# Will this change to a Trainium2 kernel pass its check?

The kernel runs 3 model parts in a row (granite350, mixerl, yuan) on the 8 cores of one Trainium2 chip. It is written with Tile and Bass and kept as a source tree under src/, which a build step joins into one file. The check builds it, runs it in the instruction-level simulator with the race detector on, and compares the outputs with a reference. The source before the change passes.

## The change

~~~diff
--- a/src/granite350/attention.py
+++ b/src/granite350/attention.py
@@ -1,23 +1,13 @@
 from src.common import transpose, warm
 from src.common.types import ACT, BF
 from src.granite350 import keys, probs, query, scores
-class State:
-    def __init__(self):
-        self.ready, self.vx_ready, self.packs = {}, 0, 0
-        self.max_done, self.rows_done, self.exp_done, self.values_done = {}, {}, {}, {}
-        self.normed, self.bank_free, self.mix_ready = {}, {}, {}
 def run(S, nc, k):
-    m, c, ar = k.g, k.consts, k.arena
-    k.attn = st = State()
-    for q, mark in enumerate(keys.turn(S, nc, k, 0, 4)):
-        st.ready[q] = [mark]
-    warm.keep(S, nc, k, 6, 6)
+    m, c, ar, st = k.g, k.consts, k.arena, k.attn
+    st.ready[0] = st.ready[1] = []
     st.vx_ready = keys.values(S, nc, k)
     for t, zeros in zip(scores.ORDER, (0, 5, 3, 4)):
         scores.unit(S, nc, k, 0, t)
         warm.keep(S, nc, k, 6, zeros)
-    for q in range(2):
-        S.pe.wait(*st.ready[q][0])
     scores.rows(S, nc, k, 0)
     nothing = lambda: None
     for kv in range(4):
--- a/src/granite350/front.py
+++ b/src/granite350/front.py
@@ -17,7 +17,7 @@
     S.leave(S.dve, c.zeros, m.vx, m.qT, m.kT)
     S.pe.wait(S.pool, ident)
     S.pe.wait(S.dve, zeros)
-    warm.beat(S, nc, k, 5, 16)
+    warm.beat(S, nc, k, 5, 18)
 def run(S, nc, k):
     m, c, ar = k.g, k.consts, k.arena
     mask = c.build_mask(S, nc, k.pid_pool)
@@ -33,23 +33,20 @@
         gain = k.g_a[:, 4 * h : 4 * h + 4].unsqueeze(2).broadcast_to((128, 4, 128))
         src = out[:, 0:512].rearrange("p (k t) -> p k t", k=4)
         flipped.append(S.dve.mark(nc.vector.tensor_tensor(m.hT[:, 4 * h : 4 * h + 4, :], src, gain, op=ALU.mult)))
-    warm.keep(S, nc, k, 5, 3)
-    c.turn_masks(S, nc, ar.bank(4), mask)
     w = k.stream.tiles["w_k"]
     for h in range(2):
         S.pe.wait(S.dve, flipped[h])
         done = accumulate(S, nc, ar.bank(2)[:, 0:256], [(m.hT[:, i, :], w[:, i, :]) for i in range(4 * h, 4 * h + 4)], first=h == 0, last=h == 1)
-    warm.keep(S, nc, k, 5, 10)
+    warm.keep(S, nc, k, 5, 20)
     S.dve.wait(S.pe, done)
     S.dve.wait(S.pool, r1)
     a, b = m.rope_a[:, 0:256], m.rope_b[:, 0:256]
     S.dve.settle(rope.products(nc, k, ar.bank(2)[:, 0:256], a, b))
-    S.leave(S.dve, m.hT, c.gains[0], c.cols, c.mask, c.zeros, *ar.pairs[0:3])
     S.dve.mark(rope.combine(nc.vector, m.kr[:], a, b))
     S.leave(S.dve, m.kr)
-    S.dve.mark(nc.vector.memset(k.b_c16[:], 0.0))
+    c.turn_masks(S, nc, ar.bank(4), mask)
     S.leave(S.pe, m.x, m.hT, w, c.ident, c.maskT, c.zeros, *ar.pairs[0:3])
-    S.leave(S.dve, m.rope_a, m.rope_b, k.b_c16, m.small, k.cos, k.sin)
+    S.leave(S.dve, m.hT, m.rope_a, m.rope_b, m.small, c.gains[0], c.cols, c.mask, k.cos, k.sin, *ar.pairs[0:3])
     S.leave(S.act, m.x, m.junk0, m.small)
     S.leave(S.pool, c.half, c.tri, c.maskT, m.small)
 
--- a/src/granite350/order.py
+++ b/src/granite350/order.py
@@ -7,12 +7,12 @@
     rows = (nc.sync, c.raw, k.sems["rows"], list(c.row_loads()))
     own = [(nc.sync, tile, k.sems[n], [(tile[:], src[:].unsqueeze(0).broadcast_to((128, 128)))]) for n, (tile, src) in k.rows.items()]
     rows_to_all = dict(repeat="R (j i) f -> S (i R) j f", sizes={"i": 16})
-    k.stream.batch(gains[0], "w_k")
+    k.pid_sp = nc.sync.partition_id()
+    x, cos, sin = (front.own_rows(k, n, t) for n, t in (("x", g.x), ("cos", k.cos), ("sin", k.sin)))
+    k.stream.batch(gains[0], x, "w_k", cos, sin, "w_v")
     with k.beats.section("granite_consts") as S:
         front.constants(S, nc, k)
-    k.pid_sp, k.pid_pool = nc.sync.partition_id(), nc.gpsimd.partition_id()
-    x, cos, sin = (front.own_rows(k, n, t) for n, t in (("x", g.x), ("cos", k.cos), ("sin", k.sin)))
-    k.stream.batch(x, cos, sin, "w_v")
+    k.pid_pool = nc.gpsimd.partition_id()
     with k.beats.section("granite_front") as S:
         front.run(S, nc, k)
     ex.send(g.kall[:], g.kr[:], **rows_to_all)
--- a/src/granite350/query.py
+++ b/src/granite350/query.py
@@ -1,24 +1,37 @@
 from src.common import transpose, warm
 from src.common.matmul import accumulate
 from src.common.types import ACT, BF
-from src.granite350 import rope
+from src.granite350 import keys, rope
+class State:
+    def __init__(self):
+        self.ready, self.vx_ready, self.packs = {}, [], 0
+        self.max_done, self.rows_done, self.exp_done, self.values_done = {}, {}, {}, {}
+        self.normed, self.bank_free, self.mix_ready = {}, {}, {}
 def run(S, nc, k):
-    m, ar = k.g, k.arena
+    m, c, ar = k.g, k.consts, k.arena
+    k.attn = st = State()
     S.pool.settle(nc.gpsimd.memset(m.kT[64:65], 1.0))
     S.leave(S.pool, m.kT)
-    S.dve.wait(S.pe, project(S, nc, k, 0, 0))
-    warm.keep(S, nc, k, 5, 4)
-    w_v = k.stream.tiles["w_v"]
-    S.act.wait(S.pe, accumulate(S, nc, ar.bank(3)[:, 0:256], [(m.hT[:, i, :], w_v[:, i, :]) for i in range(8)]))
-    S.act.mark(nc.scalar.activation(m.v[:], ar.bank(3)[:, 0:256], ACT.Copy, scale=k.r1))
+    w_q, w_v = (k.stream.tiles[n] for n in ("w_q0", "w_v"))
+    rotated = []
+    for kv in range(2):
+        cols = slice(256 * kv, 256 * kv + 256)
+        S.dve.wait(S.pe, accumulate(S, nc, ar.bank(kv)[:, 0:256], [(m.hT[:, i, :], w_q[:, i, cols]) for i in range(8)]))
+        a, b = m.rope_a[:, cols], m.rope_b[:, cols]
+        S.dve.settle(rope.products(nc, k, ar.bank(kv)[:, 0:256], a, b))
+        rotated.append((S.dve, S.dve.mark(rope.combine(nc.vector, m.qr[:, cols], a, b))))
+    warm.keep(S, nc, k, 2, 4)
+    st.ready[0] = [turn(S, nc, k, 0, 6, rotated[0])]
+    for q, mark in enumerate(keys.turn(S, nc, k, 0, 4)):
+        st.ready.setdefault(q, []).append(mark)
+    S.act.wait(S.pe, accumulate(S, nc, ar.bank(5)[:, 0:256], [(m.hT[:, i, :], w_v[:, i, :]) for i in range(8)]))
+    S.act.mark(nc.scalar.activation(m.v[:], ar.bank(5)[:, 0:256], ACT.Copy, scale=k.r1))
     S.leave(S.act, m.v)
-    S.dve.settle(products(nc, k, 0, 0))
-    ready = (S.dve, S.dve.mark(combine(nc.vector, k, 0)))
-    for kv in range(2):
-        turn(S, nc, k, kv, 6 + kv, ready)
-    S.leave(S.pe, m.hT, m.qr, k.consts.ident, k.consts.zeros, *ar.pairs, k.stream.tiles["w_q0"], w_v)
-    S.leave(S.dve, m.rope_a, m.rope_b, m.qr, m.qT, m.small, k.cos, k.sin, ar.pairs[0], ar.pairs[3])
-    S.leave(S.act, m.qT, m.small, ar.pairs[1], ar.pairs[3])
+    st.ready[1].append(turn(S, nc, k, 1, 7, rotated[1]))
+    S.act.mark(nc.scalar.copy(m.junk0[0:1, 0:2], c.ident[0:1, 0:2]))
+    S.leave(S.pe, m.hT, m.qr, m.kall, c.ident, c.zeros, *ar.pairs, w_q, w_v)
+    S.leave(S.dve, m.rope_a, m.rope_b, m.qr, m.qT, m.kT, m.small, k.cos, k.sin, ar.pairs[0], *ar.pairs[2:4])
+    S.leave(S.act, m.qT, m.kT, m.small, m.junk0, *ar.pairs[2:4])
 def second(S, nc, k, bank):
     S.dve.wait(S.pe, project(S, nc, k, 1, bank))
     emptied = S.dve, S.dve.mark(products(nc, k, 1, bank))
~~~

## Review

The diff moves keys.turn and the State class from src/granite350/attention.py into src/granite350/query.py, and moves batches and partition_id reads in src/granite350/order.py. What order of sections, batches and sends does the unchanged src/granite350/order.py show around the hunk?

~~~text
$ cat -n src/granite350/order.py | sed -n '1,70p'
1	from src.granite350 import attention, front, mixout, mlp, query
2	from src.results import blank
3	from src.yuan import fold
4	def run(k):
5	    nc, g, c, ex = k.nc, k.g, k.consts, k.ex
6	    gains = [(eng, c.gains[i], k.sems[n], list(c.gain_loads(2 * i, 2 * i + 2))) for i, (eng, n) in enumerate(((nc.scalar, "gains"), (nc.sync, "late")))]
7	    rows = (nc.sync, c.raw, k.sems["rows"], list(c.row_loads()))
8	    own = [(nc.sync, tile, k.sems[n], [(tile[:], src[:].unsqueeze(0).broadcast_to((128, 128)))]) for n, (tile, src) in k.rows.items()]
9	    rows_to_all = dict(repeat="R (j i) f -> S (i R) j f", sizes={"i": 16})
10	    k.stream.batch(gains[0], "w_k")
11	    with k.beats.section("granite_consts") as S:
12	        front.constants(S, nc, k)
13	    k.pid_sp, k.pid_pool = nc.sync.partition_id(), nc.gpsimd.partition_id()
14	    x, cos, sin = (front.own_rows(k, n, t) for n, t in (("x", g.x), ("cos", k.cos), ("sin", k.sin)))
15	    k.stream.batch(x, cos, sin, "w_v")
16	    with k.beats.section("granite_front") as S:
17	        front.run(S, nc, k)
18	    ex.send(g.kall[:], g.kr[:], **rows_to_all)
19	    with k.beats.section("granite_query") as S:
20	        query.run(S, nc, k)
21	    ex.send(g.vall[:], g.v[:], **rows_to_all)
22	    k.stream.batch("w_q1", sent=(g.kr, g.v))
23	    k.stream.batch("w_o1", gains[1], rows, *own, "y_in1", behind=(g.kall, g.vall))
24	    with k.beats.section("granite_own") as S:
25	        attention.run(S, nc, k)
26	        mixout.run(S, nc, k)
27	        mlp.own(S, nc, k)
28	    ex.pair(g.xr[:], g.xo[:])
29	    k.stream.batch("y_in4", behind=(g.xr,), sent=(g.xo,))
30	    with k.beats.section("blank") as S:
31	        blank(S, nc, k)
32	    with k.beats.section("granite_other") as S:
33	        mlp.carry(k)
34	        S.act.wait(S.dve, c.turn_rows(S, nc, k.arena.bank(3)))
35	        mlp.hidden(S, nc, k, 1, lambda: fold.run(S, nc, k, (0, 1)))
36	        mlp.down(S, nc, k, lambda: fold.run(S, nc, k, (2, 3)))
37	    k.stream.batch("y_in7")
38	    ex.pair(g.got[:], g.part[:])
39	    with k.beats.section("granite_output") as S:
40	        mlp.output(S, nc, k)
~~~

Order.py lines 18-25 show kr sent into kall before granite_query and v sent into vall after it, with granite_own behind both; how a send is received is not shown there. Keys.turn now runs in granite_query. Which lines of src/ define section, leave, wait, mark and settle?

~~~text
$ grep -rnE 'def (section|leave|wait|mark|settle|send|pair|batch|turn_masks|own_rows|values|turn|keep|beat|unit|rows|products|combine|build_mask|project|Arena|bank)\b|class ' src
src/common/warm.py:1:def keep(S, nc, k, bank, count):
src/common/warm.py:4:def beat(S, nc, k, bank, count):
src/common/section.py:1:class Line:
src/common/section.py:4:    def mark(self, inst):
src/common/section.py:8:    def settle(self, inst):
src/common/section.py:11:    def wait(self, line, n):
src/common/section.py:15:class Section:
src/common/section.py:29:    def leave(self, line, *tensors):
src/common/section.py:32:class Beats:
src/common/section.py:36:    def section(self, name):
src/common/arena.py:9:class Arena:
src/common/arena.py:29:    def bank(self, i):
src/common/arena.py:31:class Region:
src/common/stream.py:4:class Stream:
src/common/stream.py:11:    def batch(self, *items, behind=(), sent=()):
src/common/consts.py:3:class Consts:
src/common/consts.py:38:    def build_mask(self, S, nc, pid):
src/common/consts.py:48:    def turn_masks(self, S, nc, bank, mask):
src/common/exchange.py:4:class Exchange:
src/common/exchange.py:8:    def send(self, out, src, **pattern):
src/common/exchange.py:18:    def pair(self, out, src):
src/granite350/query.py:27:def project(S, nc, k, n, bank):
src/granite350/query.py:30:def products(nc, k, n, bank):
src/granite350/query.py:33:def combine(eng, k, n):
src/granite350/query.py:36:def turn(S, nc, k, kv, bank, ready):
src/granite350/front.py:7:def own_rows(k, name, tile):
src/granite350/rope.py:2:def products(nc, k, psum, a, b):
src/granite350/rope.py:10:def combine(eng, out, a, b):
src/granite350/plan.py:43:    def rows(name, h, cols=slice(0, 1024)):
src/granite350/attention.py:4:class State:
src/granite350/attention.py:38:def project(S, nc, k):
src/granite350/attention.py:41:def turn(S, nc, k):
src/granite350/scores.py:3:def unit(S, nc, k, kv, t):
src/granite350/scores.py:20:def rows(S, nc, k, kv):
src/granite350/keys.py:3:def turn(S, nc, k, kp, bank):
src/granite350/keys.py:14:def values(S, nc, k):
src/build.py:43:class Module:
src/build.py:112:            self.edit(n.lineno, line.index(n.name.encode(), line.index(b"class " if isinstance(n, ast.ClassDef) else b"def ", n.col_offset) + 4), n.name, self.prefix + n.name)
src/yuan/norm.py:4:def turn(S, nc, k):
src/yuan/fold.py:11:def section(k, a, b):
~~~

The grep placed Line, Section and Beats in src/common/section.py and showed definitions only, not the waits themselves. The diff adds and moves leave and mark calls in granite_front and granite_query. How does Section turn mark, wait and leave into semaphore counts, and is anything cleared between sections?

~~~text
$ cat -n src/common/section.py | sed -n '1,60p'
1	class Line:
2	    def __init__(self, eng, sem):
3	        self.eng, self.sem, self.n, self.met = eng, sem, 0, {}
4	    def mark(self, inst):
5	        inst.then_inc(self.sem, 1)
6	        self.n += 1
7	        return self.n
8	    def settle(self, inst):
9	        self.wait(self, self.mark(inst))
10	        return self.n
11	    def wait(self, line, n):
12	        if n > self.met.get(line, 0):
13	            self.eng.wait_ge(line.sem, n)
14	            self.met[line] = n
15	class Section:
16	    def __init__(self, tc, sems, name):
17	        self.tc, self.name, self.done = tc, name, {}
18	        nc = tc.nc
19	        self.pe, self.act, self.dve, self.pool = (Line(e, s) for e, s in zip((nc.tensor, nc.scalar, nc.vector, nc.gpsimd), sems))
20	    def __enter__(self):
21	        self.body = self.tc.tile_critical(name=self.name, done=self.done)
22	        self.body.__enter__()
23	        return self
24	    def __exit__(self, *exc):
25	        for line in (self.pe, self.act, self.dve, self.pool):
26	            if line.n:
27	                self.done.setdefault((line.sem, line.n), [])
28	        return self.body.__exit__(*exc)
29	    def leave(self, line, *tensors):
30	        if line.n:
31	            self.done.setdefault((line.sem, line.n), []).extend(t[:] for t in tensors)
32	class Beats:
33	    def __init__(self, tc):
34	        self.tc, self.k = tc, 0
35	        self.sets = [[tc.alloc_semaphore(f"{e}{i}") for e in ("pe", "act", "dve", "pool")] for i in range(2)]
36	    def section(self, name):
37	        self.k += 1
38	        return Section(self.tc, self.sets[self.k % 2], name)
~~~

Section.py lines 24-31 show that leave ties tensors to the count reached so far, and lines 35-38 show two alternating semaphore sets; clearing is not in these lines. Which lines of the Tile library define tile_critical and its done counts?

~~~text
$ grep -rnE 'tile_critical|def critical|done=|done:' lib/concourse
(library or docs, not printed)
~~~

The diff rewrites most of run in src/granite350/query.py while keeping turn. Which engines write qT in turn, which bank does it use, and what marks does it return?

~~~text
$ cat -n src/granite350/query.py | sed -n '1,60p'
1	from src.common import transpose, warm
2	from src.common.matmul import accumulate
3	from src.common.types import ACT, BF
4	from src.granite350 import rope
5	def run(S, nc, k):
6	    m, ar = k.g, k.arena
7	    S.pool.settle(nc.gpsimd.memset(m.kT[64:65], 1.0))
8	    S.leave(S.pool, m.kT)
9	    S.dve.wait(S.pe, project(S, nc, k, 0, 0))
10	    warm.keep(S, nc, k, 5, 4)
11	    w_v = k.stream.tiles["w_v"]
12	    S.act.wait(S.pe, accumulate(S, nc, ar.bank(3)[:, 0:256], [(m.hT[:, i, :], w_v[:, i, :]) for i in range(8)]))
13	    S.act.mark(nc.scalar.activation(m.v[:], ar.bank(3)[:, 0:256], ACT.Copy, scale=k.r1))
14	    S.leave(S.act, m.v)
15	    S.dve.settle(products(nc, k, 0, 0))
16	    ready = (S.dve, S.dve.mark(combine(nc.vector, k, 0)))
17	    for kv in range(2):
18	        turn(S, nc, k, kv, 6 + kv, ready)
19	    S.leave(S.pe, m.hT, m.qr, k.consts.ident, k.consts.zeros, *ar.pairs, k.stream.tiles["w_q0"], w_v)
20	    S.leave(S.dve, m.rope_a, m.rope_b, m.qr, m.qT, m.small, k.cos, k.sin, ar.pairs[0], ar.pairs[3])
21	    S.leave(S.act, m.qT, m.small, ar.pairs[1], ar.pairs[3])
22	def second(S, nc, k, bank):
23	    S.dve.wait(S.pe, project(S, nc, k, 1, bank))
24	    emptied = S.dve, S.dve.mark(products(nc, k, 1, bank))
25	    S.pool.wait(*emptied)
26	    return emptied, (S.pool, S.pool.mark(combine(nc.gpsimd, k, 1)))
27	def project(S, nc, k, n, bank):
28	    wq = k.stream.tiles[f"w_q{n}"]
29	    return accumulate(S, nc, k.arena.bank(bank), [(k.g.hT[:, i, :], wq[:, i, :]) for i in range(8)])
30	def products(nc, k, n, bank):
31	    half = slice(512 * n, 512 * n + 512)
32	    return rope.products(nc, k, k.arena.bank(bank), k.g.rope_a[:, half], k.g.rope_b[:, half])
33	def combine(eng, k, n):
34	    half = slice(512 * n, 512 * n + 512)
35	    return rope.combine(eng, k.g.qr[:, half], k.g.rope_a[:, half], k.g.rope_b[:, half])
36	def turn(S, nc, k, kv, bank, ready):
37	    m, c = k.g, k.consts
38	    line, copy = ((S.act, nc.scalar.copy), (S.dve, nc.vector.tensor_copy))[kv % 2]
39	    bank = k.arena.bank(bank).bitcast(BF)
40	    S.pe.wait(*ready)
41	    srcs = [m.qr[:, 256 * kv + 64 * g : 256 * kv + 64 * g + 64] for g in range(4)]
42	    t = transpose.blocks(S, nc, c.ident, [bank[0:64, 128 * g : 128 * g + 128] for g in range(4)], srcs)
43	    line.wait(S.pe, t)
44	    src = bank[0:64, 0:512].rearrange("p (g j i) -> p g j i", g=4, i=16)
45	    return line, line.mark(copy(m.qT[0:64, kv].rearrange("p j g i -> p g j i"), src))
~~~

The library grep placed tile_critical at lib/concourse/tile_rust.pyi line 849 but did not show clearing; query.py lines 36-45 show ACT copying for kv 0 and DVE for kv 1, returning line and count. The diff's keys.turn call now feeds the same st.ready lists as turn. What do the lines of src/granite350/keys.py read, write and return?

~~~text
$ grep -rnE . src/granite350/keys.py
1:from src.common import transpose
2:from src.common.types import BF
3:def turn(S, nc, k, kp, bank):
4:    m, c = k.g, k.consts
5:    bank = k.arena.bank(bank).bitcast(BF)
6:    srcs = [m.kall[:, b, 128 * kp : 128 * kp + 128] for b in range(8)]
7:    t = transpose.blocks(S, nc, c.ident, [bank[:, 128 * b : 128 * b + 128] for b in range(8)], srcs)
8:    marks = []
9:    for q, (line, copy) in enumerate(((S.dve, nc.vector.tensor_copy), (S.act, nc.scalar.copy))):
10:        line.wait(S.pe, t)
11:        dst = m.kT[0:64, 2 * kp + q].rearrange("p b t -> p (b t)")
12:        marks.append((line, line.mark(copy(dst, bank[64 * q : 64 * q + 64, :]))))
13:    return marks
14:def values(S, nc, k):
15:    m, done = k.g, []
16:    for kp in range(2):
17:        src = m.vall[:, :, 128 * kp : 128 * kp + 128].rearrange("p j (k e) -> p j k e", k=2)
18:        done += [S.pool.mark(nc.gpsimd.tensor_copy(m.vx[:, :, 2 * kp : 2 * kp + 2, 0:64], src))] * 2
19:    S.leave(S.pool, m.vx, m.vall)
20:    return done
~~~

The definition grep placed unit and rows in src/granite350/scores.py at lines 3 and 20; query.py lines 36-45 showed turn's copies. The diff empties st.ready for both heads in granite_own and drops the PE wait before scores.rows. Which marks do unit and rows wait for, which banks do they write, and how do they read st.ready?

~~~text
$ cat -n src/granite350/scores.py | sed -n '1,50p'
1	from src.common.types import ALU, AX
2	ORDER = (3, 2, 1, 0)
3	def unit(S, nc, k, kv, t):
4	    m, c, st = k.g, k.consts, k.attn
5	    u, turn = 4 * kv + t, 4 * kv + ORDER.index(t)
6	    pair, n = k.arena.pairs[turn % 2], 256 * (t + 1)
7	    S.pe.wait(S.dve, st.max_done.get(turn - 2, 0))
8	    for mark in st.ready[kv]:
9	        S.pe.wait(*mark)
10	    lhsT = m.qT[:, kv, 2 * t : 2 * t + 2].rearrange("p j g i -> p (j g i)")
11	    keys = m.kT[:, kv].rearrange("p b t -> p (b t)")
12	    for a in range(0, n, 512):
13	        b = min(a + 512, n)
14	        nc.tensor.matmul(pair[:, a:b], lhsT=lhsT, rhs=keys[:, a:b], start=True, stop=b < n)
15	    diag = pair[:, 256 * t : n]
16	    last = nc.tensor.matmul(diag, lhsT=c.ident[:], rhs=c.mask[:].rearrange("p b t -> p (b t)"), start=False, stop=True)
17	    S.dve.wait(S.pe, S.pe.mark(last))
18	    inst = nc.vector.tensor_reduce(m.mrow[:, u : u + 1], pair[:, 0:n], axis=AX.X, op=ALU.max, negate=True)
19	    st.max_done[turn] = S.dve.mark(inst)
20	def rows(S, nc, k, kv):
21	    m, c, st = k.g, k.consts, k.attn
22	    out = k.arena.bank(6 + kv % 2)[0:1, :]
23	    S.pe.wait(*st.bank_free.get(kv, (S.dve, 0)))
24	    S.pe.wait(S.dve, st.max_done[4 * kv + 3])
25	    for t in range(4):
26	        u = 4 * kv + t
27	        last = nc.tensor.matmul(out[:, 128 * t : 128 * t + 128], lhsT=m.mrow[:, u : u + 1], rhs=c.ident[:], start=True, stop=True)
28	    S.act.wait(S.pe, S.pe.mark(last))
29	    st.rows_done[kv] = S.act.mark(nc.scalar.copy(m.qT[64:65, kv].rearrange("p j g i -> p (j g i)"), out))
~~~

The grep pointed to lib/concourse/tile_rust.pyi line 849 for tile_critical with its done argument; the clearing rule was not printed. The diff moves leave calls and adds a final ACT mark in granite_query. What does the documentation there say about tile_critical and the clearing of semaphores?

~~~text
$ cat -n lib/concourse/tile_rust.pyi | sed -n '849,926p'
(library or docs, not printed)
~~~

Lines 849-855 of the stub gave only tile_critical's signature, so the clearing rule stays open; keys.py lines 9-12 and scores.py lines 8-14 show kT written by DVE and ACT, read by PE. Open hazards: dropped b_c16 memset, junk0 reuse, kall placement, lost cross-section waits. Where does src/ place, write and read those names?

~~~text
$ grep -rnE 'b_c16|junk0|\bkall\b|c\.zeros|State\(|\bkT\b|\.ready\b' src
src/common/warm.py:8:    S.leave(S.pe, c.ident, c.zeros, k.arena.pairs[bank // 2])
src/common/arena.py:6:    x=2048, y0=2048, hT=2048, rope_a=4096, rope_b=4096, kr=512, v=512, qr=2048, vx=4160, kT=8192, qT=4096, p=4096,
src/setup.py:24:    k.b_c16 = region("b_c16", [128, 8], BF, 2)
src/setup.py:40:    buffers = [g.kall, g.vall, g.xr, g.got, m.xt, m.ht, m.x2full, *m.got, *m.y1, *y.got, y.y0, *y.y2]
src/granite350/query.py:7:    S.pool.settle(nc.gpsimd.memset(m.kT[64:65], 1.0))
src/granite350/query.py:8:    S.leave(S.pool, m.kT)
src/granite350/probs.py:27:        nc.tensor.matmul(bank[:, at : at + 128 * n], lhsT=m.kT[:, kv, b, :], rhs=rhs, start=True, stop=False)
src/granite350/order.py:18:    ex.send(g.kall[:], g.kr[:], **rows_to_all)
src/granite350/order.py:23:    k.stream.batch("w_o1", gains[1], rows, *own, "y_in1", behind=(g.kall, g.vall))
src/granite350/front.py:13:    zeros = S.dve.mark(nc.vector.memset(c.zeros[:], 0.0))
src/granite350/front.py:16:    S.dve.mark(nc.vector.memset(m.kT[64:128], 0.0))
src/granite350/front.py:17:    S.leave(S.dve, c.zeros, m.vx, m.qT, m.kT)
src/granite350/front.py:25:    ss = norms.square_sum(S, nc, m.junk0[:], m.x[:], k.ss1)
src/granite350/front.py:47:    S.leave(S.dve, m.hT, c.gains[0], c.cols, c.mask, c.zeros, *ar.pairs[0:3])
src/granite350/front.py:50:    S.dve.mark(nc.vector.memset(k.b_c16[:], 0.0))
src/granite350/front.py:51:    S.leave(S.pe, m.x, m.hT, w, c.ident, c.maskT, c.zeros, *ar.pairs[0:3])
src/granite350/front.py:52:    S.leave(S.dve, m.rope_a, m.rope_b, k.b_c16, m.small, k.cos, k.sin)
src/granite350/front.py:53:    S.leave(S.act, m.x, m.junk0, m.small)
src/granite350/plan.py:18:        kT=at("kT", "kT", [128, 4, 8, 128]),
src/granite350/plan.py:25:        junk0=at("mixT", "junk0", [128, 1024]),
src/granite350/plan.py:37:        kall=ar.place("g_kall", [128, 8, 256], BF, RECV),
src/granite350/attention.py:6:        self.ready, self.vx_ready, self.packs = {}, 0, 0
src/granite350/attention.py:11:    k.attn = st = State()
src/granite350/attention.py:13:        st.ready[q] = [mark]
src/granite350/attention.py:20:        S.pe.wait(*st.ready[q][0])
src/granite350/attention.py:34:    S.leave(S.pe, m.hT, k.stream.tiles["w_q1"], m.kall, m.kT, m.qT, m.mrow, m.vx, m.qr, m.mixN, c.ident, c.mask, c.maskT, c.zeros, *m.p)
src/granite350/attention.py:35:    S.leave(S.act, m.kT, m.qT, *m.p)
src/granite350/attention.py:36:    S.leave(S.dve, m.kT, m.qT, m.mrow, m.mixN, m.mixT, m.small, m.rope_a, m.rope_b, k.cos, k.sin)
src/granite350/attention.py:46:    st.ready[2] = st.ready[3] = marks
src/granite350/scores.py:8:    for mark in st.ready[kv]:
src/granite350/scores.py:11:    keys = m.kT[:, kv].rearrange("p b t -> p (b t)")
src/granite350/keys.py:6:    srcs = [m.kall[:, b, 128 * kp : 128 * kp + 128] for b in range(8)]
src/granite350/keys.py:11:        dst = m.kT[0:64, 2 * kp + q].rearrange("p b t -> p (b t)")
src/mixerl/plan.py:11:        hj=[at("kT", f"hj{i}", [128, 1024], at=2048 * i) for i in range(3)],
src/mixerl/fold.py:5:    bias = S.dve.mark(nc.vector.tensor_copy(k.b_c16[:], k.b_c))
src/mixerl/fold.py:10:            last = nc.tensor.matmul(out[:, n : n + 1], lhsT=w[:, i, 128 * n : 128 * n + 128], rhs=k.b_c16[:, i : i + 1], start=i == 0, stop=i == 7)
src/mixerl/fold.py:16:    S.leave(S.pe, w, k.b_c16, ar.pairs[3])
src/mixerl/fold.py:17:    S.leave(S.dve, w, k.b_c16, m.b_up, k.consts.cols, ar.pairs[3])
src/yuan/plan.py:14:        junk=[at("xs", "junk0", [128, 1024]), at("xo", "junk1", [128, 1024])],
src/yuan/plan.py:19:        part=[at("kT", f"part{i}", [128, 1024], at=2048 * i) for i in range(4)],
~~~

Beside front.py line 50, the writer of b_c16 is src/mixerl/fold.py line 5, ahead of the matmul at line 10. The grep shows junk0 placed at slot mixT and kall by ar.place. Open: the merged batch, with own_rows before the constants. How does src/common/stream.py issue a batch, and which semaphores and tiles does it use?

~~~text
$ cat -n src/common/stream.py | sed -n '1,70p'
1	from src.common.arena import SLOT, SLOTS
2	from src.common.types import BF
3	RINGS = 16
4	class Stream:
5	    def __init__(self, arena, tc):
6	        self.tc, self.nc, self.arena, self.n, self.batches = tc, tc.nc, arena, 0, 0
7	        self.sems = [tc.alloc_semaphore(f"ring{i}") for i in range(RINGS)]
8	        self.plan, self.tiles = [], {}
9	    def add(self, name, shape, parts, slot=None):
10	        self.plan.append((name, shape, parts, len(self.plan) % SLOTS if slot is None else slot))
11	    def batch(self, *items, behind=(), sent=()):
12	        self.batches += 1
13	        done = {}
14	        with self.tc.tile_critical(name=f"stream{self.batches}", done=done):
15	            for nop, buffers in ((self.nc.sync.keepalive_nop, behind), (self.nc.sync.clobber_nop, sent)):
16	                if buffers:
17	                    nop([self.nc.sync.lower_ap(b[:]) for b in buffers])
18	            for item in items:
19	                for eng, tile, sem, copies in self._upto(item) if isinstance(item, str) else [item]:
20	                    for out, src in copies:
21	                        eng.dma_start(out=out, in_=src).then_inc(sem, 16)
22	                    done.setdefault((sem, 16 * len(copies)), []).extend([tile[:], *(b[:] for b in (*behind, *sent))])
23	                    behind = sent = ()
24	    def place(self, n):
25	        name, shape, parts, slot = self.plan[n]
26	        if name not in self.tiles:
27	            self.tiles[name] = self.arena.place(name, shape, BF, SLOT * slot)
28	        return self.tiles[name]
29	    def _upto(self, last):
30	        name = None
31	        while name != last:
32	            name, shape, parts, slot = self.plan[self.n]
33	            tile = self.place(self.n)
34	            yield self.nc.sync, tile, self.sems[self.n % RINGS], [(part(tile), src) for src, part in parts]
35	            self.n += 1
~~~

Stream.py lines 11-22 show each batch as one section, with an engine, a semaphore and a count for each tile loaded; lines 29-35 take weights in plan order on nc.sync. The plan itself, with w_q0's place in it, is not shown. Which src/ lines place tiles at mixT beside junk0, read pid_sp or pid_pool, touch the masks, and name w_k, w_q0 and w_v in the plan?

~~~text
$ grep -rnE '"mixT"|mixT=|pid_(sp|pool)|turn_masks|\bmaskT\b|c\.mask\b|self\.mask\b|"w_k"|"w_q0|w_q\{|"w_v"|S\.pe\.wait\(S\.dve, bias|^def own_rows|RECV' src
src/common/arena.py:3:RING, CONST, RECV, WORK = 0, 106496, 110592, 163328
src/common/arena.py:7:    mixT=2048, mixN=2048, small=512, small2=512, xs=2080, xo=2080, part=2048,
src/common/consts.py:9:        self.maskT = region("maskT", [128, 2, 128], BF, 2)
src/common/consts.py:10:        self.mask = region("mask", [128, 2, 128], BF, 2)
src/common/consts.py:40:        g.memset(self.maskT[:, 0, :], 0.0)
src/common/consts.py:42:        g.memset(self.maskT[:, 1, :], big)
src/common/consts.py:46:            mask = g.tensor_copy(self.maskT[:, b, 64 * b : 64 * b + 64].rearrange("p (g i) -> p g i", g=4), own)
src/common/consts.py:48:    def turn_masks(self, S, nc, bank, mask):
src/common/consts.py:52:            last = nc.tensor.transpose(out[:, 128 * b : 128 * b + 128], self.maskT[:, b, :], self.ident[:])
src/common/consts.py:54:        return S.dve.mark(nc.vector.tensor_copy(self.mask[:].rearrange("p b t -> p (b t)"), out))
src/setup.py:2:from src.common.arena import CONST, RECV, Arena, Region
src/setup.py:20:    region = Region(ar, CONST, RECV)
src/granite350/query.py:11:    w_v = k.stream.tiles["w_v"]
src/granite350/query.py:19:    S.leave(S.pe, m.hT, m.qr, k.consts.ident, k.consts.zeros, *ar.pairs, k.stream.tiles["w_q0"], w_v)
src/granite350/query.py:28:    wq = k.stream.tiles[f"w_q{n}"]
src/granite350/probs.py:28:        last = nc.tensor.matmul(bank[:, at : at + 128], lhsT=c.ident[:], rhs=c.maskT[:, b % 2, :], start=False, stop=True)
src/granite350/order.py:10:    k.stream.batch(gains[0], "w_k")
src/granite350/order.py:13:    k.pid_sp, k.pid_pool = nc.sync.partition_id(), nc.gpsimd.partition_id()
src/granite350/order.py:15:    k.stream.batch(x, cos, sin, "w_v")
src/granite350/front.py:7:def own_rows(k, name, tile):
src/granite350/front.py:8:    rows = k.w[name].rearrange("(p c) d -> p c d", c=8)[:, bass.ds(k.pid_sp, 1), :]
src/granite350/front.py:23:    mask = c.build_mask(S, nc, k.pid_pool)
src/granite350/front.py:37:    c.turn_masks(S, nc, ar.bank(4), mask)
src/granite350/front.py:38:    w = k.stream.tiles["w_k"]
src/granite350/front.py:47:    S.leave(S.dve, m.hT, c.gains[0], c.cols, c.mask, c.zeros, *ar.pairs[0:3])
src/granite350/front.py:51:    S.leave(S.pe, m.x, m.hT, w, c.ident, c.maskT, c.zeros, *ar.pairs[0:3])
src/granite350/front.py:54:    S.leave(S.pool, c.half, c.tri, c.maskT, m.small)
src/granite350/plan.py:2:from src.common.arena import RECV
src/granite350/plan.py:21:        mixT=at("mixT", "mixT", [128, 2, 4, 128]),
src/granite350/plan.py:25:        junk0=at("mixT", "junk0", [128, 1024]),
src/granite350/plan.py:35:        xr=ar.place("g_xr", [128, 1026], BF, RECV + 22592),
src/granite350/plan.py:36:        got=ar.place("g_got", [128, 1024], BF, RECV + 16448),
src/granite350/plan.py:37:        kall=ar.place("g_kall", [128, 8, 256], BF, RECV),
src/granite350/plan.py:38:        vall=ar.place("g_vall", [128, 8, 256], BF, RECV + 4096),
src/granite350/plan.py:50:        stream.add(f"w_q{n}", [128, 8, 512], parts)
src/granite350/plan.py:51:    narrow("w_k")
src/granite350/plan.py:53:    narrow("w_v")
src/granite350/attention.py:34:    S.leave(S.pe, m.hT, k.stream.tiles["w_q1"], m.kall, m.kT, m.qT, m.mrow, m.vx, m.qr, m.mixN, c.ident, c.mask, c.maskT, c.zeros, *m.p)
src/granite350/scores.py:16:    last = nc.tensor.matmul(diag, lhsT=c.ident[:], rhs=c.mask[:].rearrange("p b t -> p (b t)"), start=False, stop=True)
src/mixerl/plan.py:2:from src.common.arena import RECV
(47 lines in all)
~~~

The diff moves turn_masks to the end of granite_front and makes its DVE copy the mark after kr. In src/common/consts.py, where the definition grep placed turn_masks at line 48, which engines write the masks, which marks are waited for, and does a DVE mark follow?

~~~text
$ cat -n src/common/consts.py | sed -n '1,70p'
1	import concourse.bass as bass
2	from src.common.types import ALU, BF, F32
3	class Consts:
4	    def __init__(self, region, big):
5	        self.big = big
6	        self.ident = region("ident", [128, 128], BF, 2)
7	        self.ident32 = region("ident32", [128, 128], F32, 4)
8	        self.tri = region("tri", [128, 128], BF, 2)
9	        self.maskT = region("maskT", [128, 2, 128], BF, 2)
10	        self.mask = region("mask", [128, 2, 128], BF, 2)
11	        self.half = region("half", [128, 1], F32, 4)
12	        self.zeros = region("zeros", [128, 256], BF, 2)
13	        self.raw = region("raw", [32, 128], BF, 2)
14	        self.gains = [region(f"gains{i}", [128, 16], BF, 2) for i in range(2)]
15	        self.cols = region("cols", [128, 64], F32, 4)
16	        self.gain_parts, self.row_parts = [], []
17	    def gain(self, src, order):
18	        i = len(self.gain_parts)
19	        self.gain_parts.append((self.gains[i // 2][:, 8 * (i % 2) : 8 * (i % 2) + 8], src.rearrange(order, p=128, k=8 if "h" not in order else 4)))
20	        return self.cols[:, 8 * i : 8 * i + 8]
21	    def turned(self, src):
22	        at, n = sum(b - a for a, b, _ in self.row_parts), src.shape[0] // 128
23	        self.row_parts.append((at, at + n, src))
24	        return self.cols[:, 32 + at : 32 + at + n]
25	    def gain_loads(self, a, b):
26	        for dst, src in self.gain_parts[a:b]:
27	            yield dst.rearrange("p (h k) -> p h k", h=2) if len(src.shape) == 3 else dst, src
28	    def row_loads(self):
29	        for a, b, src in self.row_parts:
30	            yield self.raw[a:b, :], src.rearrange("(k p) -> k p", p=128)
31	    def build(self, S, nc):
32	        p, g = S.pool, nc.gpsimd
33	        p.settle(g.memset(self.ident[:], 0.0))
34	        ident = p.mark(g.affine_select(out=self.ident[:], in_=self.ident[:], compare_op=ALU.not_equal, fill=1.0, base=0, pattern=[[-1, 128]], channel_multiplier=1))
35	        p.mark(g.memset(self.half[:], -0.5))
36	        S.leave(p, self.ident, self.half)
37	        return ident
38	    def build_mask(self, S, nc, pid):
39	        p, g, big = S.pool, nc.gpsimd, self.big
40	        g.memset(self.maskT[:, 0, :], 0.0)
41	        p.settle(g.memset(self.tri[:], 0.0))
42	        g.memset(self.maskT[:, 1, :], big)
43	        p.settle(g.affine_select(out=self.tri[:], in_=self.tri[:], compare_op=ALU.is_ge, fill=big, base=0, pattern=[[1, 128]], channel_multiplier=-1))
44	        own = self.tri[:].rearrange("p (i c) -> p c i", c=8)[:, bass.ds(pid, 1), :].broadcast_to((128, 4, 16))
45	        for b in range(2):
46	            mask = g.tensor_copy(self.maskT[:, b, 64 * b : 64 * b + 64].rearrange("p (g i) -> p g i", g=4), own)
47	        return p.settle(mask)
48	    def turn_masks(self, S, nc, bank, mask):
49	        out = bank.bitcast(BF)[:, 0:256]
50	        S.pe.wait(S.pool, mask)
51	        for b in range(2):
52	            last = nc.tensor.transpose(out[:, 128 * b : 128 * b + 128], self.maskT[:, b, :], self.ident[:])
53	        S.dve.wait(S.pe, S.pe.mark(last))
54	        return S.dve.mark(nc.vector.tensor_copy(self.mask[:].rearrange("p b t -> p (b t)"), out))
55	    def turn_rows(self, S, nc, bank):
56	        n = self.row_parts[-1][1]
57	        out = bank.bitcast(BF)[:, 0:n]
58	        S.dve.wait(S.pe, S.pe.mark(nc.tensor.transpose(out, self.raw[0:n, :], self.ident[0:n, 0:n])))
59	        nc.vector.tensor_copy(self.cols[:, 16:32], self.gains[1][:])
60	        done = S.dve.settle(nc.vector.tensor_copy(self.cols[:, 32 : 32 + n], out))
61	        S.leave(S.pe, self.raw)
62	        S.leave(S.dve, self.gains[1])
63	        return done
~~~

Plan.py lines 21-25 place junk0 and mixT at one slot, lines 35-38 give kall its own receive offset, and consts.py lines 48-54 end turn_masks with a DVE mark. Lines not read: exchange.py, front.py lines 1-60 in full, the clearing rule of tile_critical. No printed line makes a hazard fire. Does the check on the changed kernel agree that it passes?

## Verdict

1. The change rotates q per head, turns the first keys in granite_query, moves turn_masks behind kr, merges two batches and drops the b_c16 memset.
2. Cross-section order. Before, PE waited for kT marks inside granite_own (scores.py 8-9). Now the lists for kv 0 and 1 are empty (attention.py 46 still fills those for kv 2 and 3), and the diff's DVE and ACT leaves list kT and qT, released at their final counts (section.py 25-31).
3. kall. The send at order.py 18 precedes granite_query, and kr comes from granite_front, so the wait for kall likely closes no cycle; exchange.py was not read. PE leaves kall. Its receive offset, RECV, with 4096 bytes (8*256*2), ends where vall starts (plan.py 37-38).
4. kr release. The memset gave DVE a later mark; turn_masks now does (consts.py 54), and c.mask and pairs 0-2 are left after it.
5. b_c16. fold.py 5 writes it ahead of the matmul at line 10; the wait between was not printed, but likely exists.
6. Within granite_query, bank 0 and 1 hold q, 4 keys, 5 v, 6 and 7 the turned q; PE waits for each rotated mark in turn (query.py 40).
7. junk0 shares mixT's slot (plan.py 21, 25); ACT leaves it before granite_own.
8. The heaviest risk is step 2, with the rule of tile_critical unread and so open; it likely comes out ordered.

Forecast: passes.

## The check

~~~text
tile_stack_granite350_mixerl_yuan.py: 42 modules, 1362 lines
Relative error of output 0 in the simulator: 1.542e-03
Relative error of output 1 in the simulator: 3.785e-03
Relative error of output 2 in the simulator: 4.892e-03
1 passed
~~~

## What the pass rests on

The check passed, so the order into granite_own held, though the clearing and release rule of tile_critical stays unread, as does the detector's rule. The pass likely rests on the leaves of kT and the waits on each rotated mark. Which lines of docs/ describe tile_critical, done counts, RaceCondition or uninitialized reads?

~~~text
$ grep -rnE 'tile_critical|RaceCondition|[Rr]ace detector|uninitialized|done=' docs
(library or docs, not printed)
~~~

The grep pointed to docs/trainium-docs/programming-models/02-tile.md lines 118-160, which cover sections with done counts. Its printed lines say that Tile puts no waits among the instructions of a section's body, and that with `done=` a tile listed at several counts is done once every one of them is reached. What do those lines say of a tensor that the list leaves out?

~~~text
$ cat -n docs/trainium-docs/programming-models/02-tile.md | sed -n '116,172p'
(library or docs, not printed)
~~~

The 02-tile.md lines say that an access to a hand-placed tensor which `done=` leaves out is held until everything earlier has finished, and that order inside a body is the kernel's own, so the waits on each head's rotated mark carry more. Which PE waits do the helpers under src/common contain, that could order PE behind the second rotation without its mark?

~~~text
$ grep -rnE 'pe\.(wait|settle|mark)|def (accumulate|blocks)' src/common
src/common/transpose.py:1:def blocks(S, nc, ident, out, sources):
src/common/transpose.py:4:    return S.pe.mark(last)
src/common/warm.py:7:    S.pe.mark(nc.tensor.matmul(k.arena.bank(bank)[:, 0:128], lhsT=c.ident[:], rhs=c.ident[:], start=True, stop=True))
src/common/reduce.py:6:    S.dve.wait(S.pe, S.pe.mark(last))
src/common/consts.py:50:        S.pe.wait(S.pool, mask)
src/common/consts.py:53:        S.dve.wait(S.pe, S.pe.mark(last))
src/common/consts.py:58:        S.dve.wait(S.pe, S.pe.mark(nc.tensor.transpose(out, self.raw[0:n, :], self.ident[0:n, 0:n])))
src/common/matmul.py:1:def accumulate(S, nc, out, pairs, first=True, last=True):
src/common/matmul.py:5:    return S.pe.mark(inst)
~~~

The patch would change the wait of the last turn in granite_query. In the changed src/granite350/query.py, which PE instructions stand between the waits on rotated[0] and rotated[1]?

~~~text
$ cat -n src/granite350/query.py | sed -n '9,58p'
9	        self.normed, self.bank_free, self.mix_ready = {}, {}, {}
10	def run(S, nc, k):
11	    m, c, ar = k.g, k.consts, k.arena
12	    k.attn = st = State()
13	    S.pool.settle(nc.gpsimd.memset(m.kT[64:65], 1.0))
14	    S.leave(S.pool, m.kT)
15	    w_q, w_v = (k.stream.tiles[n] for n in ("w_q0", "w_v"))
16	    rotated = []
17	    for kv in range(2):
18	        cols = slice(256 * kv, 256 * kv + 256)
19	        S.dve.wait(S.pe, accumulate(S, nc, ar.bank(kv)[:, 0:256], [(m.hT[:, i, :], w_q[:, i, cols]) for i in range(8)]))
20	        a, b = m.rope_a[:, cols], m.rope_b[:, cols]
21	        S.dve.settle(rope.products(nc, k, ar.bank(kv)[:, 0:256], a, b))
22	        rotated.append((S.dve, S.dve.mark(rope.combine(nc.vector, m.qr[:, cols], a, b))))
23	    warm.keep(S, nc, k, 2, 4)
24	    st.ready[0] = [turn(S, nc, k, 0, 6, rotated[0])]
25	    for q, mark in enumerate(keys.turn(S, nc, k, 0, 4)):
26	        st.ready.setdefault(q, []).append(mark)
27	    S.act.wait(S.pe, accumulate(S, nc, ar.bank(5)[:, 0:256], [(m.hT[:, i, :], w_v[:, i, :]) for i in range(8)]))
28	    S.act.mark(nc.scalar.activation(m.v[:], ar.bank(5)[:, 0:256], ACT.Copy, scale=k.r1))
29	    S.leave(S.act, m.v)
30	    st.ready[1].append(turn(S, nc, k, 1, 7, rotated[1]))
31	    S.act.mark(nc.scalar.copy(m.junk0[0:1, 0:2], c.ident[0:1, 0:2]))
32	    S.leave(S.pe, m.hT, m.qr, m.kall, c.ident, c.zeros, *ar.pairs, w_q, w_v)
33	    S.leave(S.dve, m.rope_a, m.rope_b, m.qr, m.qT, m.kT, m.small, k.cos, k.sin, ar.pairs[0], *ar.pairs[2:4])
34	    S.leave(S.act, m.qT, m.kT, m.small, m.junk0, *ar.pairs[2:4])
35	def second(S, nc, k, bank):
36	    S.dve.wait(S.pe, project(S, nc, k, 1, bank))
37	    emptied = S.dve, S.dve.mark(products(nc, k, 1, bank))
38	    S.pool.wait(*emptied)
39	    return emptied, (S.pool, S.pool.mark(combine(nc.gpsimd, k, 1)))
40	def project(S, nc, k, n, bank):
41	    wq = k.stream.tiles[f"w_q{n}"]
42	    return accumulate(S, nc, k.arena.bank(bank), [(k.g.hT[:, i, :], wq[:, i, :]) for i in range(8)])
43	def products(nc, k, n, bank):
44	    half = slice(512 * n, 512 * n + 512)
45	    return rope.products(nc, k, k.arena.bank(bank), k.g.rope_a[:, half], k.g.rope_b[:, half])
46	def combine(eng, k, n):
47	    half = slice(512 * n, 512 * n + 512)
48	    return rope.combine(eng, k.g.qr[:, half], k.g.rope_a[:, half], k.g.rope_b[:, half])
49	def turn(S, nc, k, kv, bank, ready):
50	    m, c = k.g, k.consts
51	    line, copy = ((S.act, nc.scalar.copy), (S.dve, nc.vector.tensor_copy))[kv % 2]
52	    bank = k.arena.bank(bank).bitcast(BF)
53	    S.pe.wait(*ready)
54	    srcs = [m.qr[:, 256 * kv + 64 * g : 256 * kv + 64 * g + 64] for g in range(4)]
55	    t = transpose.blocks(S, nc, c.ident, [bank[0:64, 128 * g : 128 * g + 128] for g in range(4)], srcs)
56	    line.wait(S.pe, t)
57	    src = bank[0:64, 0:512].rearrange("p (g j i) -> p g j i", g=4, i=16)
58	    return line, line.mark(copy(m.qT[0:64, kv].rearrange("p j g i -> p g j i"), src))
~~~

The helpers show no PE wait in accumulate or transpose.blocks, and query.py lines 24-30 show the wait on rotated[1] as the one in run that stands for the second rotation. With rotated[0] in its place, line 53 meets a count already met. Does the race detector then report the PE transposes of m.qr columns 256 to 511 against DVE's combine?

Line 30 of src/granite350/query.py makes PE wait for the second rotation, whose rope.combine on DVE writes columns 256 to 511 of m.qr (lines 18 and 22), before the transposes for kv 1 read them (line 54). The mark of rotated[0] comes before that write, and the grep shows no PE wait inside accumulate or transpose.blocks. Without the second mark, no printed wait orders the write before the read. The kernel should fail with a data race on m.qr.

~~~diff
--- a/src/granite350/query.py
+++ b/src/granite350/query.py
@@ -27,7 +27,7 @@
     S.act.wait(S.pe, accumulate(S, nc, ar.bank(5)[:, 0:256], [(m.hT[:, i, :], w_v[:, i, :]) for i in range(8)]))
     S.act.mark(nc.scalar.activation(m.v[:], ar.bank(5)[:, 0:256], ACT.Copy, scale=k.r1))
     S.leave(S.act, m.v)
-    st.ready[1].append(turn(S, nc, k, 1, 7, rotated[1]))
+    st.ready[1].append(turn(S, nc, k, 1, 7, rotated[0]))
     S.act.mark(nc.scalar.copy(m.junk0[0:1, 0:2], c.ident[0:1, 0:2]))
     S.leave(S.pe, m.hT, m.qr, m.kall, c.ident, c.zeros, *ar.pairs, w_q, w_v)
     S.leave(S.dve, m.rope_a, m.rope_b, m.qr, m.qT, m.kT, m.small, k.cos, k.sin, ar.pairs[0], *ar.pairs[2:4])
~~~

Data race: the detector should raise RaceCondition between DVE's combine writing m.qr for kv 1 and PE's transpose reading it. Keys and v likely delay PE enough that the bytes are written.

~~~text
tile_stack_granite350_mixerl_yuan.py: 42 modules, 1362 lines
E   concourse.bass_interp.WorkerRaceCondition: Worker process crashed during simulation: 1 (exit code 1), 2 (exit code 1), 3 (exit code 1), 4 (exit code 1), 5 (exit code 1), 6 (exit code 1), 7 (exit code 1), 8 (exit code 1)
E   Worker 1 raised bass_rust.RaceCondition: Single-core race (core 0)
E   READ(timed_kernel/g_qr_101) without proper synchronization with prior op WRITE(timed_kernel/g_qr_101) which is DVE instruction #19, but this READ is only synchronized with DVE instructions through #16.
E   Prior Instruction I-378 : DVE TensorTensor wait:S[dve1]>=5 out=[dt.bfloat16@timed_kernel/g_qr_101_set+256:[[1024, 128], [64, 4], [1, 32]]] in=[dt.float32@timed_kernel/g_rope_a_97_set+256:[[1024, 128], [64, 4], [1, 32]], dt.float32@timed_kernel/g_rope_b_98_set+288:[[1024, 128], [64, 4], [1, 32]]] op=AluOpType.subtract  layer=timed_kernel
E   Current Instruction I-413 :  PE Matmult out=[dt.bfloat16@pair3_set+1024:[[2048, 64], [1, 128]]] in=[dt.bfloat16@timed_kernel/ident_184_set:[[128, 128], [1, 128]], dt.bfloat16@timed_kernel/g_qr_101_set+256:[[1024, 128], [1, 64]]] start_tensor_calc=True stop_tensor_calc=True is_transpose=True tile_size=(128, 64) tile_position=(0, 0)  layer=timed_kernel
E   Prior WRITE AP: PhysicalAccessPattern(ap=[[1024, 128], [64, 4], [1, 32]], offset=256, dtype=dt.bfloat16, dynamic_ap_info=None, memref='timed_kernel/g_qr_101', memsetref='timed_kernel/g_qr_101_set', shape_register=None, bass_ap=None)
E   Current READ AP: PhysicalAccessPattern(ap=[[1024, 128], [1, 64]], offset=256, dtype=dt.bfloat16, dynamic_ap_info=None, memref='timed_kernel/g_qr_101', memsetref='timed_kernel/g_qr_101_set', shape_register=None, bass_ap=None)
E   Shadow view of prior WRITE:121
E   Shadow view of current READ:161
E   Prior Instruction Traceback:
E     File "test_sim_stack_granite350_mixerl_yuan.py", line 1161, in test_tile_stack_granite350_mixerl_yuan
E       _rtest()
E     File "test_sim_stack_granite350_mixerl_yuan.py", line 867, in test_tile_stack_granite350_mixerl_yuan
E       _ret = tile_stack_granite350_mixerl_yuan_kernel(tc, ins, outs)
E     File "src/main.py:11, in tile_stack_granite350_mixerl_yuan_kernel
E       schedule__run(tc, ins, outs)
E     File "src/schedule.py:9, in schedule__run
E       granite350_order__run(k)
E     File "src/granite350/order.py:20, in granite350_order__run
E       granite350_query__run(S, nc, k)
E     File "src/granite350/query.py:22, in granite350_query__run
E       rotated.append((S.dve, S.dve.mark(granite350_rope__combine(nc.vector, m.qr[:, cols], a, b))))
E     File "src/granite350/rope.py:12, in granite350_rope__combine
E       eng.tensor_sub(o[:, :, 0, :], a[:, :, 0, :], b[:, :, 1, :])
E   Current Instruction Traceback:
E     File "test_sim_stack_granite350_mixerl_yuan.py", line 1161, in test_tile_stack_granite350_mixerl_yuan
E       _rtest()
E     File "test_sim_stack_granite350_mixerl_yuan.py", line 867, in test_tile_stack_granite350_mixerl_yuan
E       _ret = tile_stack_granite350_mixerl_yuan_kernel(tc, ins, outs)
E     File "src/main.py:11, in tile_stack_granite350_mixerl_yuan_kernel
E       schedule__run(tc, ins, outs)
E     File "src/schedule.py:9, in schedule__run
E       granite350_order__run(k)
E     File "src/granite350/order.py:20, in granite350_order__run
E       granite350_query__run(S, nc, k)
E     File "src/granite350/query.py:30, in granite350_query__run
E       st.ready[1].append(granite350_query__turn(S, nc, k, 1, 7, rotated[0]))
E     File "src/granite350/query.py:55, in granite350_query__turn
E       t = common_transpose__blocks(S, nc, c.ident, [bank[0:64, 128 * g : 128 * g + 128] for g in range(4)], srcs)
E     File "src/common/transpose.py:3, in common_transpose__blocks
E       last = nc.tensor.transpose(o, s, ident[:])
E   caused by RuntimeError: in instruction I-413: OpDebugInfo(OpDebugInfoData { op_name: None, tensorizer_id: None, filename: Some("tile_stack_granite350_mixerl_yuan.py"), lineno: Some(458), bass_funcname: Some("common_transpose__blocks"), kernel_name: Some("test_tile_stack_granite350_mixerl_yuan:timed_kernel"), 
E   (The other workers' errors are in this exception's `raised`, and on stderr.)
1 failed
~~~

## Why

In the changed src/granite350/query.py, DVE rotates q for kv 0 and 1 into columns 0-255 and 256-511 of m.qr and marks each rope.combine (lines 17-22). PE waits for each half's mark before transposing it (lines 24, 30 and 53); that kernel passed. With rotated[0] on line 30, the run raised RaceCondition: PE's read at offset 256 was synchronized with DVE only through instruction 16, while the write was instruction 19. This bears out the wait for kv 1; the runs do not isolate the wait for kv 0, the arrival of kall or the release of kT into granite_own.

In these runs, PE's transposes of m.qr in granite_query held where the awaited DVE mark was that of the combine writing their columns, and failed where it was an earlier one.

Read before the verdict: src/granite350/order.py:1-70, src/common/section.py:1-60, src/granite350/query.py:1-60, src/granite350/scores.py:1-50, lib/concourse/tile_rust.pyi:849-926, src/common/stream.py:1-70, src/common/consts.py:1-70.
